# Will this change to a Trainium2 kernel pass its check?

The kernel runs 3 model parts in a row (gemma, jetmoe, whisper) on the 8 cores of one Trainium2 chip. It is written with Tile and Bass and kept as a source tree under src/, which a build step joins into one file. The check builds it, runs it in the instruction-level simulator with the race detector on, and compares the outputs with a reference. The source before the change passes.

## The change

~~~diff
--- a/src/gemma/down.py
+++ b/src/gemma/down.py
@@ -13,6 +13,7 @@
     k.half_product = accumulate(nc, y[:], pairs[:half], last=False)
     yield
     k.last_product = accumulate(nc, y[:], pairs[half:], first=False)
+    yield
     square_sum(nc, y[:], k.mine[t][:, 2:3], k.junk[:], ROOT_D)
     nc.vector.tensor_tensor(out=k.y2[t % 2][:], in0=y[:], in1=k.g_m2[:], op=ALU.mult)
 def output_columns(k, t):
--- a/src/gemma/order_mlp.py
+++ b/src/gemma/order_mlp.py
@@ -65,10 +65,13 @@
     run(steps, 1)
     if t:
         share(k, t - 1, "z")
-    if t > 1:
-        output_columns(k, t - 2)
+    if t == 3:
+        output_columns(k, 1)
     if between:
         between()
+    run(steps, 1)
+    if t == 2:
+        output_columns(k, 0)
     run(steps)
     if t == 0:
         k.ex_hid.settle()
--- a/src/schedule.py
+++ b/src/schedule.py
@@ -48,6 +48,7 @@
     third_part(j)
     down_tile(g, 3, lambda: fourth_part(j))
     begin_start(j)
+    load_slots_in_use(j)
     last_share(g)
     turn_half(j, 0, 0)
     gather(j, 0)
@@ -56,7 +57,6 @@
     gather(j, 1)
     turn_half(j, 1, 0)
     output_columns(g, 3)
-    load_slots_in_use(j)
     load_flag(j)
     place_last_bank(j)
     turn_half(j, 1, 1)
~~~

## Review

The diff splits down_tile's steps with a new yield in src/gemma/down.py, moves output_columns in src/gemma/order_mlp.py and load_slots_in_use in src/schedule.py. What do down_tile's steps and output_columns in src/gemma/down.py read and write, and from which tiles?

~~~text
$ cat -n src/gemma/down.py | sed -n '1,60p'
1	from src.common.exchange import slots
2	from src.common.handover import store_on_root
3	from src.common.matmul import accumulate, scaled_sum
4	from src.common.norms import square_sum
5	from src.common.types import ALU, P, SP
6	from src.gemma.config import COLS, D, NG, ROOT_D
7	from src.gemma.oproj import scale
8	ORDER = [(r, g, j) for some in (range(6), (6, 7)) for g in range(NG) for r in some for j in range(3)]
9	def down(k, t):
10	    nc, y = k.nc, k.map.bank("y2", [P, COLS], turn=t)
11	    pairs = [(k.hid[t, g][:, r, j, :], k.w_down[9 * r + 3 * g + j]) for r, g, j in ORDER]
12	    half = len(pairs) // 2
13	    k.half_product = accumulate(nc, y[:], pairs[:half], last=False)
14	    yield
15	    k.last_product = accumulate(nc, y[:], pairs[half:], first=False)
16	    square_sum(nc, y[:], k.mine[t][:, 2:3], k.junk[:], ROOT_D)
17	    nc.vector.tensor_tensor(out=k.y2[t % 2][:], in0=y[:], in1=k.g_m2[:], op=ALU.mult)
18	def output_columns(k, t):
19	    own = k.x1[:, t, :]
20	    scaled_sum(k.nc, own, k.y2[t % 2][:], scale(k, t, "z"), own)
21	    k.ex_out.everyone(k.out_all[t][:], own, **slots(1)).wait()
22	def store(k, tiles):
23	    moves = []
24	    for t in tiles:
25	        rows, out = k.out_all[t][:].rearrange("p r c -> p (r c)"), k.out[P * t : P * t + P, :]
26	        moves += [(out[:, c : c + 768], rows[:, c : c + 768]) for c in range(0, D, 768)]
27	    store_on_root(k, {SP: moves})
~~~

down writes k.y2[t % 2] at line 17 after line 15, and output_columns reads k.y2[t % 2] at line 20, so tile t and tile t-2 share a slot. In which order does down_tile, in the diff's second file src/gemma/order_mlp.py, now run the steps, the shares, between and output_columns for t equal to 2 and 3?

~~~text
$ cat -n src/gemma/order_mlp.py | sed -n '1,80p'
1	from src.common.order import run
2	from src.gemma.config import NT
3	from src.gemma.down import down, output_columns
4	from src.gemma.loads import load_down, load_gate_up
5	from src.gemma.mlp import gate_up, gate_up_pipeline, send_hidden
6	from src.gemma.oproj import mlp_input, mlp_scale, residual, share
7	from src.gemma.plan import place_hidden
8	def first_units(k):
9	    k.hid = {}
10	    place_hidden(k, range(3))
11	    s0, s1, s2, s3 = (mlp_scale(k, t) for t in range(NT))
12	    u0, u1, u2, u3 = (gate_up(k, 0, t, t) for t in range(NT))
13	    share(k, 3, "y")
14	    share(k, 1, "x")
15	    run(u0, 1)
16	    residual(k, 2)
17	    run(u0, 1)
18	    share(k, 2, "x")
19	    mlp_input(k, 2)
20	    run(s0, 1)
21	    run(u0, 1)
22	    residual(k, 3)
23	    run(s0)
24	    run(u0)
25	    run(u1, 1)
26	    share(k, 3, "x")
27	    mlp_input(k, 3)
28	    run(u1, 1)
29	    run(s1, 1)
30	    run(u1, 1)
31	    run(s1)
32	    run(u1)
33	    run(u2, 3)
34	    run(s2, 1)
35	    place_hidden(k, (3,))
36	    k.ex.settle()
37	    k.ex_hid = k.net.open(k.hid.values(), sends=12, lanes=5)
38	    load_gate_up(k, 2, None)
39	    load_down(k, "wo", 8)
40	    send_hidden(k, 0, 0, 0)
41	    send_hidden(k, 0, 1, 1)
42	    run(u3, 1)
43	    run(s2)
44	    run(u2)
45	    send_hidden(k, 0, 2, 2)
46	    run(u3, 1)
47	    run(s3, 1)
48	    run(u3, 1)
49	    run(s3)
50	    run(u3)
51	    send_hidden(k, 0, 3, 3)
52	def other_units(k, g):
53	    if g == 1:
54	        load_down(k, "w0", 21)
55	    for t in range(NT):
56	        n = NT * g + t
57	        if n >= len(k.hid_mine):
58	            k.ex_hid.release(k.hid_mine[n % len(k.hid_mine)])
59	        gate_up_pipeline(k, g, t, n)
60	        send_hidden(k, g, t, n)
61	    if g == 1:
62	        load_down(k, "w1_down", 7, "w1")
63	def down_tile(k, t, between=None):
64	    steps = down(k, t)
65	    run(steps, 1)
66	    if t:
67	        share(k, t - 1, "z")
68	    if t > 1:
69	        output_columns(k, t - 2)
70	    if between:
71	        between()
72	    run(steps)
73	    if t == 0:
74	        k.ex_hid.settle()
75	        k.ex.settle()
76	        k.map.free("work")
77	    k.map.free(f"hid{t}")
78	    if t == NT - 1:
79	        k.map.free("wo", "w0", "w1_down")
80	def last_share(k):
~~~

For t equal to 2, output_columns(k, 0) now follows the second matmul half but precedes square_sum and the write of y2[0]; for t equal to 3 output_columns(k, 1) stays before between. Open hazards: sends of ex_out crossing the between parts, and the earlier load_slots_in_use. In src/schedule.py, third hunk of the diff, what surrounds these calls?

~~~text
$ cat -n src/schedule.py | sed -n '1,80p'
1	from src.common.handover import in_place, to_everyone
2	from src.common.order import Warm, look_back
3	from src.gemma.config import NT
4	from src.gemma.order_attention import attention_half
5	from src.gemma.down import output_columns, store as store_gemma
6	from src.gemma.plan import place_output
7	from src.gemma.order_mlp import down_tile, end as end_gemma, first_units, last_share, other_units
8	from src.jetmoe.combine import store, sum_batch
9	from src.jetmoe.config import D as D_JETMOE, EARLY, LAST, OWN, RING, TB, batch_columns
10	from src.jetmoe.loads import load_gates, load_ring, weight_pieces
11	from src.jetmoe.order import (
12	    begin_start, collect_first, end, fall_back, first_part, fourth_part, gate_projection, gather, last_rows, last_sums,
13	    last_tiles, rows, second_part, settle, shared_tile, third_part, turn_half, up_projection,
14	)
15	from src.jetmoe.overflow import load_flag
16	from src.jetmoe.plan import add_slots, place_gates, place_last_bank, place_ring
17	from src.jetmoe.route import load_slots_in_use
18	from src.whisper.config import D as D_WHISPER
19	from src.whisper.loads import load_first, load_second
20	from src.whisper.order import (
21	    background, before_x, first_norm, first_residual, mix, mlp_half as whisper_mlp, queries, scores, second_residual,
22	    self_attention, spread_vectors,
23	)
24	from src.whisper.plan import open_exchange, place_first, place_late, place_middle, place_small, place_x
25	def early_pieces(j, end, after=None):
26	    first = len(j.ring.slots)
27	    add_slots(j, end)
28	    load_ring(j, first, end, window=2, after=after)
29	def gemma(g, j):
30	    attention_half(g)
31	    place_gates(j)
32	    load_gates(j)
33	    first_units(g)
34	    other_units(g, 1)
35	    other_units(g, 2)
36	def gemma_to_jetmoe(g, j):
37	    place_output(g)
38	    j.x = in_place(g.out_all, D_JETMOE)
39	    j.pieces = weight_pieces(j.ins)
40	    place_ring(j)
41	    down_tile(g, 0)
42	    early_pieces(j, 3, g.half_product)
43	    first_part(j)
44	    early_pieces(j, EARLY)
45	    down_tile(g, 1)
46	    second_part(j)
47	    down_tile(g, 2)
48	    third_part(j)
49	    down_tile(g, 3, lambda: fourth_part(j))
50	    begin_start(j)
51	    last_share(g)
52	    turn_half(j, 0, 0)
53	    gather(j, 0)
54	    output_columns(g, 2)
55	    turn_half(j, 0, 1)
56	    gather(j, 1)
57	    turn_half(j, 1, 0)
58	    output_columns(g, 3)
59	    load_slots_in_use(j)
60	    load_flag(j)
61	    place_last_bank(j)
62	    turn_half(j, 1, 1)
63	    shared_tile(j, 0)
64	    gather(j, 2)
65	    turn_half(j, 2, 0)
66	    shared_tile(j, 1)
67	    turn_half(j, 2, 1)
68	    end_gemma(g)
69	def jetmoe(g, j, w):
70	    store_gemma(g, range(NT - 1))
71	    look_back(g.nc, [g.out_all[NT - 1]])
72	    add_slots(j, RING)
73	    load_ring(j, EARLY, RING)
74	    store_gemma(g, [NT - 1])
75	    last_tiles(j)
76	    g.map.free("rows")
77	    j.map.free("hidden")
78	    fall_back(j)
79	    j.map.free("keep", "temp")
80	    place_x(w)
~~~

load_slots_in_use now stands directly after begin_start(j) and before last_share, both turn_half calls of row 0, gather 0 and gather 1; only fourth_part is passed as between. The import at line 17 of src/schedule.py points to src/jetmoe/route.py. What does load_slots_in_use read and write, and which engine does it use?

~~~text
$ cat -n src/jetmoe/route.py | sed -n '1,80p'
1	import concourse.bass as bass
2	from src.common.matmul import copy, product
3	from src.common.registers import load_values
4	from src.common.types import ACT, ALU, AX, BF16, DVE, F32, I32, P, PE
5	from src.jetmoe.config import CAP, E, OWN, TB, WIN
6	CLAMPED = "clamped just above"
7	def make_tables(k):
8	    pool, scratch = k.nc.gpsimd, k.map
9	    pid = k.index.on(pool)
10	    diff = scratch.tile("route", "diff_i", [P, P], I32)
11	    pool.iota(diff[:], pattern=[[1, P]], base=0, channel_multiplier=-1)
12	    pool.tensor_scalar(k.lower[:], diff[:], 0.0, None, ALU.is_gt)
13	    col = scratch.tile("route", "col_i", [P, CAP], I32)
14	    pool.iota(col[:], pattern=[[1, CAP]], base=1, channel_multiplier=0)
15	    pool.tensor_copy(k.iota1[:], col[:])
16	    own = scratch.tile("route", "own_i", [P, E], I32)
17	    pool.iota(own[:], pattern=[[-16, E]], base=0, channel_multiplier=1)
18	    pool.memset(k.before[:], 1.0)
19	    pool.tensor_scalar(k.before[:, 0:E], own[:], 0.0, None, ALU.is_lt)
20	    second = scratch.tile("route", "second", [P, OWN], BF16)
21	    pool.tensor_scalar(second[:], diff[:, 0:OWN], -float(OWN), None, ALU.is_equal)
22	    pool.tensor_tensor(k.pair[:], k.const.ident[:, 0:OWN], second[:], ALU.add)
23	    step = scratch.tile("route", "step_i", [P, 2 * E - 1], I32)
24	    pool.iota(step[:], pattern=[[1, 2 * E - 1]], base=1 - E, channel_multiplier=0)
25	    peak = scratch.tile("route", "peak", [P, 2 * E - 1], F32)
26	    pool.tensor_scalar(peak[:], step[:], 0.0, None, ALU.is_equal)
27	    pool.tensor_copy(k.is_mine[:], peak[:, bass.ds(pid * -1 + (E - 1), E)])
28	def count_routed(k):
29	    nc, tile = k.nc, k.map.tile
30	    k.mask = tile("route", "mask", [P, TB, E], F32)
31	    nc.vector.tensor_scalar(k.mask[:], k.gates[:], 0.0, None, ALU.not_equal)
32	    k.run = tile("route", "run", [P, TB, E], F32)
33	    nc.vector.memset(k.run[:, 0, :], 0.0)
34	    copy(nc, DVE, k.run[:, 1, :], k.mask[:, 0, :])
35	    for b in range(2, TB):
36	        nc.vector.tensor_tensor(k.run[:, b, :], k.run[:, b - 1, :], k.mask[:, b - 1, :], ALU.add)
37	    nc.vector.tensor_tensor(k.total[:], k.run[:, TB - 1, :], k.mask[:, TB - 1, :], ALU.add)
38	    copy(nc, DVE, k.gT[:], k.gT16[:])
39	def number_slots(k):
40	    nc = k.nc
41	    k.route_ps = k.map.bank("route", [P, 512])
42	    earlier = k.route_ps[:, 0:E]
43	    product(nc, earlier, k.lower[:], k.total[:])
44	    pos = k.map.tile("route", "pos", [P, TB, E], F32)
45	    spread = earlier.rearrange("p (b e) -> p b e", b=1).to_broadcast([P, TB, E])
46	    nc.vector.tensor_tensor(pos[:], k.run[:], spread, ALU.add)
47	    nc.vector.scalar_tensor_tensor(k.pos1[:], pos[:], 1.0, k.mask[:], ALU.add, ALU.mult)
48	def pick_mine(k):
49	    nc = k.nc
50	    sel = k.is_mine[:].rearrange("p (b e) -> p b e", b=1)
51	    prod = k.map.tile("route", "prod", [P, TB, E], F32)
52	    nc.vector.tensor_tensor(prod[:], k.pos1[:], sel.to_broadcast([P, TB, E]), ALU.mult)
53	    mine = k.map.tile("route", "mine", [P, TB], F32)
54	    nc.vector.tensor_reduce(mine[:], prod[:], AX, ALU.add)
55	    for b in range(TB):
56	        nc.vector.tensor_scalar(k.pick[:, b, :], k.iota1[:], mine[:, b : b + 1], None, ALU.is_equal)
57	def owner_totals(k):
58	    nc, tile = k.nc, k.map.tile
59	    both = tile("route", "both", [P, 2, E], F32)
60	    nc.vector.tensor_tensor(both[:, 0, :], k.total[:], k.is_mine[:], ALU.mult)
61	    nc.vector.tensor_tensor(both[:, 1, :], k.before[:, 0:E], k.is_mine[:], ALU.mult)
62	    sums = tile("route", "sums", [P, 2], F32)
63	    nc.vector.tensor_reduce(sums[:], both[:], AX, ALU.add)
64	    k.mine_total = tile("route", "mine_total", [P, 1], BF16)
65	    copy(nc, DVE, k.mine_total[:], sums[:, 0:1])
66	    k.own_before = tile("route", "own_before", [P, OWN], BF16)
67	    copy(nc, DVE, k.own_before[:], sums[:, 1:2].to_broadcast([P, OWN]))
68	def load_window_starts(k):
69	    k.start_of = [0, *load_values(k, k.starts[0:1, 1:E], [DVE, ACT], 0, CAP - WIN, CLAMPED)]
70	def load_slots_in_use(k):
71	    (k.n_slots,) = load_values(k, k.starts[0:1, E : E + 1], [PE], 16, CAP, CLAMPED)
72	def window_product(k):
73	    out = k.route_ps[0:1, 16 : 16 + E + 1]
74	    product(k.nc, out, k.mine_total[:], k.before[:])
75	    return out
76	def window_starts(k, out):
77	    nc = k.nc
78	    nc.vector.tensor_scalar(k.starts[:, 0:E], out[:, 0:E], float(CAP - WIN), None, ALU.min)
79	    nc.vector.tensor_scalar(k.starts[:, E : E + 1], out[:, E : E + 1], float(CAP), 16.0, ALU.min, ALU.max)
~~~

load_slots_in_use calls load_values on PE from column E of k.starts, which window_starts writes at line 79. New hazard: PE may read starts before it is written, or wait there for something ordered behind itself. In src/jetmoe/order.py, imported by src/schedule.py, where do begin_start, third_part and fourth_part place window_starts and the PE work?

~~~text
$ cat -n src/jetmoe/order.py | sed -n '20,99p'
20	from src.jetmoe.shared import shared_activate, shared_gather, shared_products, shared_rows_exchange, shared_turn
21	FETCHING = (PE, DVE, ACT, POOL, SP)
22	def first_part(k):
23	    place_early(k)
24	    load_shared(k)
25	    load_own_gates(k)
26	    k.nc.scalar.preload_act_table(AF.Silu)
27	    k.warm = Warm(k, make_zeros(k, "zeros"), lambda bank: k.bank[bank])
28	    make_tables(k)
29	    overflow_limits(k)
30	    count_routed(k)
31	def second_part(k):
32	    number_slots(k)
33	    pick_mine(k)
34	    owner_totals(k)
35	    owned_mask(k)
36	def third_part(k):
37	    owned_products(k)
38	    first, held = window_product(k), overflow_product(k)
39	    window_starts(k, first)
40	    overflow_counts(k, held)
41	    owned_positions(k)
42	    weigh_rows(k)
43	def fourth_part(k):
44	    overflow_flag(k)
45	    weigh_turn(k)
46	    load_window_starts(k)
47	def begin_start(k):
48	    k.map.free("route")
49	    place_start(k)
50	    k.squares, k.hs = [], []
51	def turn_half(k, b, h):
52	    transpose_tile(k, b, h)
53	    evacuate_tile(k, b, h)
54	def gather(k, b):
55	    sum_squares(k, b)
56	    gather_tile(k, b)
57	def shared_tile(k, b, scaled=False):
58	    shared_products(k, b)
59	    if not scaled:
60	        norm_scale(k, b)
61	    k.hs.append(shared_activate(k, b))
62	def last_tiles(k):
63	    last = TB - 1
64	    k.tc.mark_branch_hint_location("dense", "LikelyTaken", engines=FETCHING)
65	    norm_scale(k, last - 1)
66	    gather(k, last)
67	    for h in range(2):
68	        turn_half(k, last, h)
69	    norm_scale(k, last)
70	    slot_scales_prepare(k, 0, last)
71	    slot_scales_prepare(k, last, TB)
72	    shared_tile(k, last - 1, scaled=True)
73	    slot_scales(k)
74	    evacuate_gathered(k, (ND - 1, *range(0, 4)))
75	    shared_products(k, last)
76	    evacuate_gathered(k, range(4, BLOCKS_BEFORE))
77	    for b in range(last):
78	        shared_turn(k, b, k.hs[b])
79	    keep_own_rows(k)
80	def fall_back(k):
81	    with k.tc.If(k.overflows > 0, label="dense"):
82	        dense(k)
83	def gate_projection(k, *hand_over):
84	    place_experts(k)
85	    k.p = Pipeline(k)
86	    open_exchange(k, *hand_over)
87	    gate_section(k, k.p)
88	def up_projection(k):
89	    arrivals = shared_gather(k)
90	    place_routed(k)
91	    up_section(k, k.p)
92	    for arrival in arrivals:
93	        arrival.wait()
94	    place_send(k)
95	def rows(k):
96	    down_section(k, k.p)
97	    k.map.free("sg", "hs_all")
98	    shared_rows_exchange(k)
99	    k.arrivals = [send_rows(k, i) for i in range(LAST)]
~~~

Program order has window_starts in third_part before the new PE load, so starts is written earlier; the allocation of k.starts is still open after begin_start frees route. output_columns(k, 0) now follows the second matmul half. What do scale and share, imported from src/gemma/oproj.py by down.py and order_mlp.py, do, and on which bank?

~~~text
$ cat -n src/gemma/oproj.py | sed -n '1,80p'
1	from src.common.exchange import slots, stacked
2	from src.common.matmul import accumulate_in_steps, copy, evacuate_scaled, scaled_sum, turn
3	from src.common.norms import rsqrt_of_rows, share_as_row, square_sum
4	from src.common.spread import diagonal, sum_rows
5	from src.common.types import ALU, BF16, DVE, P
6	from src.gemma.config import COLS, EPS, ROOT_D
7	def share(k, t, n):
8	    i, block = "yxz".index(n), k.ex_out if n == "z" else k.ex
9	    row, landing = k.row[n][32 * t : 32 * t + 1, :], k.rows[n][32 * t : 32 * t + 8, :]
10	    k.last_row = share_as_row(k, block, "row_" + n, k.mine[t][:, i : i + 1], row, landing)
11	def output_projection(k, t):
12	    nc = k.nc
13	    y = k.map.bank("y", [P, COLS], turn=t)
14	    pairs = [(k.mixT[t][:, i // 2, i % 2, :], k.wo[:, i, :]) for i in range(16)]
15	    yield from accumulate_in_steps(nc, y[:], pairs, (7,))
16	    square_sum(nc, y[:], k.mine[t][:, 0:1], k.junk[:], ROOT_D)
17	    nc.vector.tensor_tensor(out=k.yg[t][:], in0=y[:], in1=k.g_a2[:], op=ALU.mult)
18	def scale(k, t, n):
19	    i, eight = 2 * "yxz".index(n), slice(32 * t, 32 * t + 8)
20	    return rsqrt_of_rows(k, "sum_" + n, k.rows[n][eight, :], k.const.ones32[eight, 0:1], EPS, k.r[t][:, i : i + 2])
21	def residual(k, t):
22	    r = scale(k, t, "y")
23	    scaled_sum(k.nc, k.x1[:, t, :], k.yg[t][:], r, k.xs[:, t, :])
24	    square_sum(k.nc, k.x1[:, t, :], k.mine[t][:, 1:2], k.junk[:], ROOT_D)
25	def mlp_input(k, t):
26	    nc, x1 = k.nc, k.x1[:, t, :]
27	    main, rest = (x1[:, cols].rearrange("p (m j) -> p j m", j=2) for cols in (slice(0, 256), slice(256, 288)))
28	    ps = k.map.bank("x1T", [P, 4, P], BF16)
29	    turn(nc, k.const.ident, [(ps[:, j, :], main[:, j, :]) for j in range(2)])
30	    turn(nc, k.const.ident, [(ps[0:16, 2 + j, :], rest[:, j, :]) for j in range(2)])
31	    a, b = k.x1T[t]
32	    evacuate_scaled(nc, DVE, a[:], ps[:, 0:2, :], k.gm[:])
33	    landing = k.h_main[t][:].rearrange("p (R j) q -> p R j q", j=2)
34	    k.ex.everyone(landing, a[:], **slots(2)).wait()
35	    k.last_x1T = evacuate_scaled(nc, DVE, b[:], ps[0:16, 2:4, :], k.gr[:])
36	    k.ex.everyone(k.h_rest[t][:], b[:], **stacked(2)).wait()
37	def mlp_scale(k, t):
38	    diagonal(k, k.diag[:], scale(k, t, "x"))
39	    yield
40	    ps = k.map.bank("r2", [P, P])
41	    sum_rows(k, ps[:], k.diag[:])
42	    copy(k.nc, DVE, k.r2[:, t, :], ps[:])
~~~

scale hands rsqrt_of_rows the bank name sum_z and share hands share_as_row the bank name row_z, so those banks stand beside y2 while an accumulation is open or finished. src/gemma/plan.py, imported at order_mlp.py line 7, may hold the plan. Which bank numbers do y2, sum_z, row_z and route-time tiles get, and in which groups do y2 and out_all lie?

~~~text
$ cat -n src/gemma/plan.py | sed -n '20,99p'
20	        k.w_all[name, 0] = m.tile("w0", f"{name}0", [P, 16, 384])
21	def place_attention(k):
22	    m = k.map
23	    k.xT = [m.tile("hid1", f"xT{u}", [P, KD, 256]) for u in range(2)]
24	    k.mixT = [m.tile("hid3", f"mixT{t}", [P, N_CORES, 2, P]) for t in range(NT)]
25	    k.cs = m.tile("w1", "cs", [P, 3, T])
26	    k.rot = m.tile("w1", "rot", [P, 2, NT, P])
27	    k.k_mine = [m.tile("w2", f"k_mine{u}", [P, 256]) for u in range(2)]
28	    k.v_mine = [m.tile("w2", f"v_mine{u}", [P, 2, P]) for u in range(2)]
29	    k.k_raw = [m.tile("w1", f"k_raw{u}", [P, 2, 256]) for u in range(2)]
30	    k.kT = [m.tile("w1", f"kT{u}", [P, 2, 256]) for u in range(2)]
31	    k.v = [m.tile("w1", f"v{u}", [P, 2, 2, P]) for u in range(2)]
32	    k.tmp_k = [m.tile("w1", f"tmp_k{i}", [P, 2, 256]) for i in range(2)]
33	    k.tmp_q = [m.tile("w1", f"tmp_q{i}", [P, 2, P]) for i in range(2)]
34	    k.q_raw = [m.tile("w1", f"q_raw{i}", [P, 2, P]) for i in range(2)]
35	    k.qT = [m.tile("w2", f"qT{t}", [P, 2, P]) for t in range(NT)]
36	    k.mix = [m.tile("w2", f"mix{t}", [P, 2, P]) for t in range(NT)]
37	    k.att = [
38	        m.tiles("w2", [(f"th{i}", [P, 384], F32), (f"p{i}", [P, 384]), (f"pT{i}", [P, 384])])
39	        | m.tiles("work", [(f"st{i}", [P, 8], F32)])
40	        for i in range(2)
41	    ]
42	    k.yg = [m.tile("w2", f"yg{t}", [P, COLS], F32) for t in range(NT)]
43	    k.junk = m.tile("keep", "junk", [P, COLS])
44	    k.junk_x = m.tile("w2", "junk_x", [P, D])
45	    k.sx, k.sx_eps, k.ra = (m.tile("work", name, [P, NT], F32) for name in ("sx", "sx_eps", "ra"))
46	def place_mlp(k):
47	    m = k.map
48	    k.h_main = [m.tile("h2", f"h_main{t}", [P, 16, P]) for t in range(NT)]
49	    k.h_rest = [m.tile("h2", f"h_rest{t}", [P, 2, P]) for t in range(NT)]
50	    k.row = {n: m.tile("work", f"row_{n}", [P, P], F32) for n in "yx"}
51	    k.rows = {n: m.tile("work", f"rows_{n}", [P, P], F32) for n in "yx"}
52	    k.mine = [m.tile("keep", f"mine{t}", [P, 8], F32) for t in range(NT)]
53	    k.r = [m.tile("keep", f"roots{t}", [P, 8], F32) for t in range(NT)]
54	    k.x1 = m.tile("keep", "x1_mine", [P, NT, COLS])
55	    k.x1T = [(m.tile("work", f"x1T{t}", [P, 2, P]), m.tile("work", f"x1r{t}", [16, 2, P])) for t in range(NT)]
56	    k.r2 = m.tile("work", "r2", [P, NT, P], F32)
57	    k.diag = m.tile("work", "diag", [P, P], F32)
58	    k.gate = m.tile("work", "gate", [P, 3, P], F32)
59	    k.gelu = [m.tile("work", f"gelu{i}", [P, 3, P]) for i in range(2)]
60	    k.up = [m.tile("work", f"up{i}", [P, 3, P]) for i in range(2)]
61	    k.hid_mine = [m.tile("work", f"hid_mine{i}", [P, 3, P]) for i in range(5)]
62	def open_early(k):
63	    landing = [*k.k_raw, *k.v, *k.mixT, *k.rows.values(), *k.h_main, *k.h_rest]
64	    k.ex = k.net.open(landing, sends=24, lanes=6)
65	def place_hidden(k, tiles):
66	    for t in tiles:
67	        k.map.free(f"hid{t}")
68	        k.hid.update({(t, g): k.map.tile(f"hid{t}", f"hid{t}{g}", [P, N_CORES, 3, P]) for g in range(NG)})
69	def place_output(k):
70	    m = k.map
71	    m.free("h2", "w2", "wr")
72	    k.y2 = [m.tile("mine", f"y2_{i}", [P, COLS], F32) for i in range(2)]
73	    k.row["z"], k.rows["z"] = (m.tile("mine", name, [P, P], F32) for name in ("row_z", "rows_z"))
74	    k.out_all = [m.tile("rows", f"out{t}", [P, N_CORES, COLS]) for t in range(NT)]
75	    k.ex_out = k.net.open([k.rows["z"], *k.out_all], sends=8, lanes=8)
~~~

y2 and out_all lie in groups mine and rows, and ex_out opens at line 75 with eight sends; the bank numbers and route-time tiles were not shown. Those stay open until the bank table is read. From load_slots_in_use and y2 in the diff: where does src/ define load_values, and place or use starts, n_slots and the y2 bank?

~~~text
$ grep -rnE 'load_values|"starts"|k\.starts|n_slots|sum_z|row_z|y2|"sum_|def bank|BANKS|ex_out|def everyone|def rsqrt_of_rows|def share_as_row|def run|def place_start|free\("mine' src
src/jetmoe/down.py:6:    COMPLETE, CUT_BANKS, DOWN, DOWN_BANKS, GROUPS, LAST, NF, N_BANKS, N_GROUPS, N_PIECES, PER_BANK, SEND_BEHIND, SUMS, TB,
src/jetmoe/down.py:7:    TURN_BANKS, WIN, in_batch,
src/jetmoe/down.py:12:    return next((b, blk - first) for b, (first, n) in enumerate(DOWN_BANKS) if first <= blk < first + n)
src/jetmoe/down.py:42:    if name not in CUT_BANKS[g]:
src/jetmoe/down.py:44:    nc, b = k.nc, CUT_BANKS[g][name]
src/jetmoe/down.py:45:    at, n = DOWN_BANKS[b]
src/jetmoe/down.py:56:    nc.tensor.wait_ge(p.cut[g], len(CUT_BANKS[g]))
src/jetmoe/down.py:59:    elif TURN_BANKS[g] == TURN_BANKS[g - 1]:
src/jetmoe/down.py:61:    for u, b in enumerate(TURN_BANKS[g]):
src/jetmoe/down.py:69:    src, dst = k.bank[TURN_BANKS[g][u]][:].bitcast(BF16)[:, 0:width], k.y_send[i][:, u, at : at + width]
src/jetmoe/down.py:88:                see_hidden(k, p, N_BANKS)
src/jetmoe/config.py:2:from src.common.plan import BANKS
src/jetmoe/config.py:24:N_BANKS = 8
src/jetmoe/config.py:34:DOWN_BANKS = ((0, 3), (3, 3), (6, 2), (8, 2), (10, 3), (13, 3))
src/jetmoe/config.py:35:CUT_BANKS, TURN_BANKS, SUM_BANKS = (BANKS["jetmoe"][name] for name in ("cut", "turned", "sums"))
src/jetmoe/overflow.py:3:from src.common.registers import load_values
src/jetmoe/overflow.py:33:    (k.overflows,) = load_values(k, k.flag[0:1, 0:1], [PE, DVE, ACT, POOL, SP], 0, 1, "counts are not negative")
src/jetmoe/route.py:3:from src.common.registers import load_values
src/jetmoe/route.py:69:    k.start_of = [0, *load_values(k, k.starts[0:1, 1:E], [DVE, ACT], 0, CAP - WIN, CLAMPED)]
src/jetmoe/route.py:71:    (k.n_slots,) = load_values(k, k.starts[0:1, E : E + 1], [PE], 16, CAP, CLAMPED)
src/jetmoe/route.py:78:    nc.vector.tensor_scalar(k.starts[:, 0:E], out[:, 0:E], float(CAP - WIN), None, ALU.min)
src/jetmoe/route.py:79:    nc.vector.tensor_scalar(k.starts[:, E : E + 1], out[:, E : E + 1], float(CAP), 16.0, ALU.min, ALU.max)
src/jetmoe/plan.py:5:    BATCHES, CAP, D, DSL, E, FSJ, FSL, IN_SBUF, ND, NF, N_BANKS, OWN, PIECE, RING, T, TB, batch_width,
src/jetmoe/plan.py:24:    k.starts = m.tile("early", "starts", [1, E + 1], I32)
src/jetmoe/plan.py:36:def place_start(k):
src/jetmoe/plan.py:46:    k.bank = [None, *(m.bank("all", [P, 512], turn=i) for i in range(1, N_BANKS))]
src/jetmoe/routed.py:5:    BLOCKS_BEFORE, BLOCKS_PER_PIECE, ND, NF, N_BANKS, N_GROUPS, N_PIECES, PER_BANK, SUMS, TB,
src/jetmoe/routed.py:29:    def run(self, order, before=()):
src/jetmoe/routed.py:56:    for b in range(N_BANKS):
src/jetmoe/routed.py:65:        waits = [(p.filled, N_BANKS + b + 1)]
src/jetmoe/routed.py:73:        nc.tensor.move_shape([k.shape_reg], [[(1, k.n_slots)]])
src/jetmoe/routed.py:80:    freed_by_act = {(0, PER_BANK * b): lambda b=b: wait(p.gated, b + 1) for b in range(N_BANKS)}
src/jetmoe/routed.py:82:    done = {(p.started, 1): [k.hid, *k.bank, *slots], (p.upped, N_BANKS): [k.sg, k.hT]}
src/jetmoe/combine.py:5:from src.jetmoe.config import BATCHES, CAP, E, GROUPS, IN_SBUF, OWN, QOWN, SUM_BANKS, TB, WIN, batch_columns, in_batch
src/jetmoe/combine.py:33:    width, (_, at) = GROUPS[g][1] * P // len(SUM_BANKS[g]), in_batch(g)
src/jetmoe/combine.py:34:    for n, (name, b) in enumerate(SUM_BANKS[g].items()):
src/whisper/cross_kv.py:64:    def bank(shape):
src/schedule.py:122:def run_program(g, j, w):
src/gemma/order_mlp.py:83:    k.ex_out.settle()
src/gemma/down.py:10:    nc, y = k.nc, k.map.bank("y2", [P, COLS], turn=t)
(69 lines in all)
~~~

starts is placed in group early at src/jetmoe/plan.py line 24 and n_slots is used at src/jetmoe/routed.py line 73; the y2 bank number was not shown, and the list was cut before all share lines. Line 2 of src/jetmoe/config.py points to BANKS in src/common/plan.py. Which banks do y2, sum_z, row_z and route share, and where does group early lie?

~~~text
$ cat -n src/common/plan.py | sed -n '1,80p'
1	SBUF_BYTES = 212_832
2	BANK_BYTES = 2048
3	N_BANKS = 8
4	def _stack(base, sizes):
5	    spans = {}
6	    for name, size in sizes.items():
7	        spans[name] = (base, size)
8	        base += size
9	    return spans
10	def _end(spans, name):
11	    return sum(spans[name])
12	_GEMMA = _stack(
13	    0,
14	    {
15	        "hid0": 18432,
16	        "hid1": 18432,
17	        "hid2": 18432,
18	        "hid3": 18432,
19	        "wo": 9216,
20	        "h2": 18432,
21	        "wr": 9216,
22	        "w0": 24576,
23	        "w1": 24576,
24	        "w2": 24576,
25	        "work": 22400,
26	        "keep": 4288,
27	        "gates": 256,
28	    },
29	)
30	_ALL = {"const": (_end(_GEMMA, "gates"), 1568)}
31	_GEMMA["w1_down"] = (_GEMMA["w1"][0], 8064)
32	_GEMMA["rows"] = (_GEMMA["w2"][0], 18432)
33	_GEMMA["mine"] = (_end(_GEMMA, "rows"), 4736)
34	def _slots(*places):
35	    spans = [(_GEMMA[name][0] + offset + 8192 * i, 8192) for name, offset, count in places for i in range(count)]
36	    return {f"slot{i}": span for i, span in enumerate(spans)}
37	_JETMOE = {
38	    **_slots(("w1", 8064, 2), ("wr", 0, 1), ("hid0", 0, 2), ("hid1", 0, 2), ("hid2", 0, 2), ("hid3", 0, 2)),
39	    "shared": (_GEMMA["work"][0], 16896),
40	    "early": (_GEMMA["work"][0] + 16896, 5504),
41	    "gates": _GEMMA["gates"],
42	    "route": (_GEMMA["h2"][0], 4512),
43	    "hidden": (_GEMMA["h2"][0], 3200),
44	    "zeros": (_GEMMA["wr"][0] + 8192, 1024),
45	    "hs_all": (_GEMMA["hid3"][0] + 16384, 11264),
46	    "arrive": (_GEMMA["h2"][0], 8192),
47	    "near": (_GEMMA["h2"][0] + 8192, 10240),
48	    "xT": (_GEMMA["w0"][0], 16384),
49	    "routed": (_GEMMA["w0"][0], 16384),
50	    "rows": (_GEMMA["w0"][0] + 16384, 16256),
51	    "sg": (_GEMMA["rows"][0], 14784),
52	    "temp": (_GEMMA["mine"][0], 3584),
53	    "keep": _GEMMA["keep"],
54	    "send": (_GEMMA["work"][0], 8192),
55	    "dense_a": (_GEMMA["hid3"][0] + 16384, 11264),
56	    "dense_b": (_GEMMA["rows"][0], 11264),
57	    "dense_w": (_GEMMA["h2"][0], 18432),
58	}
59	def _on(name, offset, size):
60	    return (_JETMOE[name][0] + offset, size)
61	_WHISPER = {
62	    "x": (_end(_JETMOE, "temp"), 2560),
63	    "load1": _on("sg", 0, 18432),
64	    "load2": _on("hs_all", 0, 11264),
65	    "load3": _on("shared", 8192, 8704),
66	    "keep": _on("keep", 0, 4288),
67	    "temp": _on("temp", 0, 3584),
68	    "w_mid": _on("slot5", 0, 18432),
69	    "w_up": _on("slot7", 0, 18432),
70	    "w_down": _on("slot3", 0, 18432),
71	    "memT": _on("slot9", 0, 16384),
72	    "kv": _on("routed", 0, 16384),
73	    "land": _on("slot0", 0, 16384),
74	    "small": _on("slot2", 0, 8192),
75	    "residual": _on("early", 0, 5504),
76	    "late1": _on("rows", 0, 12288),
77	    "residual2": _on("rows", 12288, 3968),
78	    "late2": _on("arrive", 0, 8192),
79	}
80	PLAN = {"all": _ALL, "gemma": _GEMMA, "jetmoe": _JETMOE, "whisper": _WHISPER}
~~~

early spans 5504 bytes from the base of work plus 16896 and route lies on h2, so freeing route leaves starts in place; the bank table was not in these lines. It decides the hazard that sum_z, row_z or a JetMoE bank shares the bank of y2 while its pending half or result is live. Which bank numbers do lines 81 onward of src/common/plan.py give?

~~~text
$ cat -n src/common/plan.py | sed -n '81,150p'
81	BANKS = {
82	    "gemma": {
83	        "xT": (0, 1, 6),
84	        "k": 2,
85	        "v": 3,
86	        "q": (4, 5),
87	        "rot": 7,
88	        "scores": 6,
89	        "pT": 1,
90	        "mix": 7,
91	        "g_a2": 0,
92	        "g_m2": 2,
93	        "y": (2, 3),
94	        "row_y": 1,
95	        "row_x": 7,
96	        "row_z": 0,
97	        "sum_y": 0,
98	        "sum_x": 6,
99	        "sum_z": 0,
100	        "x1T": 0,
101	        "r2": 6,
102	        "w_gate": (4, 2),
103	        "w_up": (5, 3),
104	        "w_gate_section": (0, 2, 4),
105	        "w_up_section": (1, 3, 5),
106	        "y2": (6, 7),
107	    },
108	    "jetmoe": {
109	        "route": 5,
110	        "weigh": 4,
111	        "all": tuple(range(N_BANKS)),
112	        "x_turned": (6, 0),
113	        "shared": (0, 0, 6, 0),
114	        "shared_turned": (6, 7),
115	        "shared_rows": (6, 7),
116	        "gathered": (1, 2, 3, 4, 5, 7),
117	        "dense": (1, 2, 3, 6),
118	        "cut": ({"vector": 0, "scalar": 1}, {"vector": 2, "scalar": 3}, {"vector": 4}, {"scalar": 5}),
119	        "turned": ((6, 7), (6, 7), (6, 7), (6, 7)),
120	        "sums": ({"vector": 0, "scalar": 1}, {"vector": 2, "scalar": 3}, {"vector": 2}, {"scalar": 3}),
121	    },
122	    "whisper": {
123	        "ln_rows": 5,
124	        "b_qkv": 4,
125	        "hT": (7, 5),
126	        "x_own": 4,
127	        "qk": 6,
128	        "v": 7,
129	        "qkT": 5,
130	        "qkcT": 7,
131	        "self_scores": (6, 5, 7),
132	        "self_pT": 6,
133	        "self_mix": 5,
134	        "memT": (0, 1),
135	        "kv": (2, 3, 4),
136	        "kv_last": (6, 7),
137	        "columns": (5, 6),
138	        "gram": 7,
139	        "cq_rows": 0,
140	        "cq_gb": 5,
141	        "cq": 7,
142	        "cqT": 7,
143	        "cqcT": 5,
144	        "cross_scores": (0, 3),
145	        "cross_pT": (0, 1, 3, 4),
146	        "norm": 0,
147	        "cross_mix": (2, 5),
148	        "upgb": 4,
149	        "x2T": 7,
150	        "up": (0, 1, 2, 3, 4),
~~~

y2 takes bank 6 or 7 by turn, sum_z and row_z both bank 0, route 5, weigh 4 and x_turned 6 or 0, so output_columns does not land on an open y2 bank. The PE load from starts is an open hazard. From line 3 of src/jetmoe/route.py: how does load_values in src/common/registers.py do the read?

~~~text
$ cat -n src/common/registers.py | sed -n '1,60p'
1	from src.common.types import N_CORES
2	def load_values(k, src, engines, low, high, reason):
3	    _, values = k.nc.values_load_multi_w_load_instructions(
4	        src, engines=engines, min_val=low, max_val=high, skip_runtime_bounds_check_because=reason
5	    )
6	    return values
7	class CoreIndex:
8	    def __init__(self, nc):
9	        self.nc, self.held = nc, {}
10	    def on(self, queue):
11	        if queue not in self.held:
12	            self.held[queue] = queue.partition_id()
13	        return self.held[queue]
14	def by_core(k, engine, queue, values):
15	    nc = k.nc
16	    regs = {name: nc.alloc_register(engine=engine, name="core_" + name) for name in values}
17	    for _, rank in k.net.topology.arms(engine):
18	        for name, value in values.items():
19	            queue.reg_mov(regs[name], value(rank))
20	    largest = {name: max(value(r) for r in range(N_CORES)) for name, value in values.items()}
21	    return {
22	        name: nc.snap(reg, engines=[engine], donate=True, min_val=0, max_val=largest[name])
23	        for name, reg in regs.items()
24	    }
~~~

load_values passes starts and the named engines to nc.values_load_multi_w_load_instructions, and its own lines hold no clear or count; register room was not shown. Open: whether the later output_columns(k, 0), through everyone(...).wait(), meets another send's count or blocks an engine. From line 1 of src/gemma/down.py: in src/common/exchange.py, which semaphores do everyone and wait use, and in what order?

~~~text
$ cat -n src/common/exchange.py | sed -n '1,80p'
1	import concourse.bass as bass
2	from concourse.kernels.custom_comms import collective
3	from src.common.topology import Topology
4	from src.common.types import ALL, ALU, POOL, as_ap
5	RING = 42
6	EVERY_PAIR = 16
7	def _dims(n):
8	    return " ".join("abcd"[:n])
9	def slots(n):
10	    return dict(repeat=f"R p {_dims(n)} -> S p R {_dims(n)}")
11	def stacked(n):
12	    return dict(repeat=f"R p {_dims(n)} -> S (R p) {_dims(n)}")
13	def dealt(n):
14	    return dict(rearrange=f"R (S p) {_dims(n)} -> S (R p) {_dims(n)}")
15	class Arrival:
16	    def __init__(self, block, slot, count, landing):
17	        self.block, self.slot, self.count, self.landing = block, slot, count, landing
18	    def wait(self):
19	        self.block.cc.wait_inc(self.slot, self.count, acquire=self.landing)
20	class Exchange:
21	    STREAMS = 4
22	    def __init__(self, tc):
23	        self.tc, self.nc = tc, tc.nc
24	        self.topology = Topology(tc)
25	        self.opened = 0
26	    def open(self, outs, sends, lanes, ledger=False):
27	        block = Block(self, f"stream{self.opened % self.STREAMS}", outs, sends, lanes, ledger, first=not self.opened)
28	        self.opened += 1
29	        return block
30	    def sum_to_owners(self, parts, mine):
31	        collective(self.tc, "ReduceScatter", ALU.add, ALL, ins=[parts], outs=[mine])
32	class Block:
33	    def __init__(self, net, stream, outs, sends, lanes, ledger, first):
34	        self.net, self.nc, self.ledger = net, net.nc, ledger
35	        n = RING if first else sends + lanes
36	        self.block = net.tc.collective(
37	            replica_groups=ALL, shared_outs=[as_ap(o) for o in outs], sems=n, stream=stream
38	        )
39	        self.cc = self.block.__enter__()
40	        slots = list(self.cc.sems)[n - sends - lanes :]
41	        self.arrivals, self.lanes = slots[:sends], slots[sends:]
42	        self.unread = []
43	        self.unread_by_root = []
44	    @property
45	    def last_send(self):
46	        return self.cc.last_trigger
47	    def _sent(self):
48	        if self.block is not None:
49	            self.block.__exit__(None, None, None)
50	            self.block = None
51	    def _lane(self):
52	        if self.ledger:
53	            return self.lanes[0]
54	        lane = self.lanes.pop(0)
55	        self.lanes.append(lane)
56	        while any(u[0] is lane for u in self.unread):
57	            self._settle_oldest()
58	        return lane
59	    def everyone(self, dst, src, tracked=False, **pattern):
60	        slot, how = self.arrivals.pop(0), {}
61	        if not tracked:
62	            lane = how["local_sem"] = self._lane()
63	            self.unread.append((lane, self.nc.gpsimd.remote_dma_broadcast_local_sem_inc, [src]))
64	        count = self.cc.remote_dma_broadcast_einops(dst, src, remote_sem=slot, **how, **pattern)
65	        self._sent()
66	        return Arrival(self, slot, count, [dst])
67	    def both(self, piece):
68	        return self.swap(lambda parity: [(flip, [piece(parity)]) for flip in (1, 0)])
69	    def swap(self, moves):
70	        slot, lane, topology = self.arrivals.pop(0), self._lane(), self.net.topology
71	        for arm, rank in topology.arms(POOL):
72	            chosen, transfers = moves(rank % 2), []
73	            for n, (flip, pieces) in enumerate(chosen):
74	                peer = topology.peer(arm, rank ^ flip).pa
75	                to = [([src], [bass.Dst(dst, rid=peer.rid, pnc=peer.pnc, write_sem=slot.sem)]) for dst, src in pieces]
76	                mask = topology.share(arm, rank ^ flip, n, len(chosen))
77	                copy = dict(pieces=to, alu_op=bass.HOSTGEN_ALU_COPY)
78	                transfers.append(bass.RemoteDMATransfer(dma_engine_mask=mask, **copy))
79	            self.cc.remote_dma_fused(transfers, local_sem=lane)
80	        every = [piece for parity in range(2) for _, pieces in moves(parity) for piece in pieces]
~~~

The last lines show that everyone pops a separate arrival slot for each send and takes a lane, with eight sends and eight lanes open for ex_out, so the moved send meets no other count. The engine of wait_inc was not shown, nor were the register limits on PE or the body of run. Does the changed kernel pass the check on these lines?

## Verdict

1. The change splits down after the second matmul half, moves output_columns(k, 0) behind that half for t=2, leaves output_columns(k, 1) before between for t=3, and puts load_slots_in_use right after begin_start.
2. y2 slot: down.py 17 writes y2[t % 2] and line 20 reads it for t-2. The read still precedes square_sum and that write in program order, so the overwrite keeps its order.
3. Banks: common/plan.py gives y2 6 and 7, row_z and sum_z 0. The scale product for tile 0 therefore cannot land on the finished, unread sum of tile 2.
4. Exchange: the order stays z0, z1, out0, z2, out1. exchange.py 60 pops a separate arrival per send, and plan.py 75 opens eight sends and eight lanes, so no count is shared.
5. starts: route.py 78-79 writes it in third_part, before the new load. It lies in early, while begin_start frees route, so the memory stays. The load follows its writer.
6. The heaviest risk is PE blocking at that load. Its writer needs window_product, which PE issues earlier; fourth_part, which stands before the load, and share 3 and the turns, which stand behind it, are not needed by starts. No cycle appears.
7. Still open, weighed as small: the body of run, the wait_inc engine and the PE register room, since n_slots merely lives longer. The changed kernel likely passes.

Forecast: passes.

## The check

~~~text
tile_stack_gemma_jetmoe_whisper_b.py: 50 modules, 3252 lines
Relative error of output 0 in the simulator: 7.878e-03
Relative error of output 1 in the simulator: 8.921e-03
Relative error of output 2 in the simulator: 1.002e-02
1 passed
~~~

## What the pass rests on

The check passed, with relative errors 7.878e-03, 8.921e-03 and 1.002e-02 on outputs 0, 1 and 2. The run does not single out a reason. In the diff, output_columns(k, 0) stands before run(steps), and down.py lines 17 and 20 put tiles 0 and 2 in one y2 slot. What does the check report when that read comes after the overwrite?

The safety of the change rests on program order at t=2: output_columns(k, 0) must read y2[0] before the last step of down(k, 2) writes y2[0] at the tensor_tensor line of src/gemma/down.py. With the two swapped, Tile likely orders the read after the later write, so nothing races or hangs; tile 0 then adds tile 2's scaled columns to its own residual with tile 0's scale. The rows of output tile 0 should be wrong, while tile 2 still finds its own y2.

~~~diff
--- a/src/gemma/order_mlp.py
+++ b/src/gemma/order_mlp.py
@@ -70,9 +70,9 @@
     if between:
         between()
     run(steps, 1)
+    run(steps)
     if t == 2:
         output_columns(k, 0)
-    run(steps)
     if t == 0:
         k.ex_hid.settle()
         k.ex.settle()
~~~

The build and the simulator run should finish without a race or deadlock, and the comparison should fail as wrong values: at least one output, likely output 0, should have a relative error far above 1e-02.

~~~text
tile_stack_gemma_jetmoe_whisper_b.py: 50 modules, 3252 lines
Relative error of output 0 in the simulator: 4.090e-01
Relative error of output 1 in the simulator: 4.288e-01
Relative error of output 2 in the simulator: 8.881e-01
E   AssertionError: relative error 4.089503e-01 > 2e-2 in output 0
E   assert 0.4089503452901816 < 0.02
1 failed
~~~

## Why

In src/gemma/down.py, down writes k.y2[t % 2] and output_columns reads k.y2[t % 2], so tiles 0 and 2 share y2[0]. At t=2 the changed src/gemma/order_mlp.py calls output_columns(k, 0) after the second matmul half but before the closing run(steps), where down(k, 2) writes that slot. The changed kernel passed. With just those two swapped, the check reported relative errors of 4.090e-01, 4.288e-01 and 8.881e-01 and failed on output 0. The runs do not isolate the earlier load_slots_in_use; in program order, its load of k.starts still follows window_starts, which third_part calls.

In these runs, reading tile 0's y2[0] before tile 2's write held, and reading it after that write gave wrong values; the original source also reads first.

Read before the verdict: src/gemma/down.py:1-60, src/gemma/order_mlp.py:1-80, src/schedule.py:1-80, src/jetmoe/route.py:1-80, src/jetmoe/order.py:20-99, src/gemma/oproj.py:1-80, src/gemma/plan.py:20-99, src/common/plan.py:1-80, src/common/plan.py:81-150, src/common/registers.py:1-60, src/common/exchange.py:1-80.
